# Will this change to a Trainium2 kernel pass its check?

The kernel runs 3 model parts in a row (unet, mamba780, pythia1b) on the 8 cores of one Trainium2 chip. It is written with Tile and Bass and kept as a source tree under src/, which a build step joins into one file. The check builds it, runs it in the instruction-level simulator with the race detector on, and compares the outputs with a reference. The source before the change passes.

## The change

~~~diff
--- a/src/common/order.py
+++ b/src/common/order.py
@@ -38,9 +38,13 @@
     def open(self, name):
         counts = self.sets[self.turn % SETS]
         self.turn += 1
-        done, s = {}, Section(counts)
+        done, s, nc = {}, Section(counts), self.tc.nc
         with self.tc.tile_critical(name=name, done=done):
             yield s
+            for c, engine in zip(counts, (nc.tensor, nc.scalar, nc.vector, nc.gpsimd)):
+                if c.n in c.early and c.tensors:
+                    c.hold(engine)
+                    c.up(engine.nop())
             for c in counts:
                 for n, tensors in sorted({**c.early, **({c.n: c.early.get(c.n, []) + c.tensors} if c.n else {})}.items()):
                     done[(c.sem, n)] = views(tensors)
--- a/src/mamba/prep.py
+++ b/src/mamba/prep.py
@@ -42,19 +42,20 @@
                         line.up(V.tensor_scalar(out=h[:, t, :], in0=src, scalar1=gain, scalar2=None, op0=ALU.mult))
                     else:
                         line.up(A.activation(out=h[:, t, :], in_=src, func=ACT.Copy, scale=gain))
-                    line.done(h)
+            if b >= 3:
+                line.done(h)
         s.pool.hold(V)
         for i in range(3):
             s.dve.hold(T, s.dve.up(V.tensor_scalar(out=dg[:, i, :], in0=a["eye"][:, :], scalar1=rs[:, i : i + 1], scalar2=None, op0=ALU.mult)))
             ins = T.matmul(a.bank[SCALE][:, 128 * i : 128 * i + 128], lhsT=a["ones32"][:, :], rhs=dg[:, i, :], start=True, stop=True)
         s.pe.hold(V, s.pe.up(ins))
         s.dve.up(V.tensor_copy(out=R[:, :], in_=a.bank[SCALE][:, 0:POS]))
+        s.dve.done(R, rs)
         s.pe.hold(V, kept)
         tail = a.half(RES)[:, 0:320].rearrange("p (c t) -> p c t", t=32)
         s.dve.up(V.tensor_copy(out=res[:, 0:10, :], in_=tail[:, :, 8:32]))
         s.dve.up(V.tensor_copy(out=res[:, 10:12, :], in_=tail[:, 0:2, 8:32]))
-        s.pool.owns(rs)
-        s.dve.owns(R, dg, rs, res, a["eye"], junk, ss)
+        s.dve.owns(dg, res, a["eye"], junk, ss)
         s.pe.owns(dg, a["ones32"])
         s.all_own(*y0, col, ident, *a.bank[0:7])
 def wrap(k):
--- a/src/mamba/rows.py
+++ b/src/mamba/rows.py
@@ -30,5 +30,6 @@
             s.dve.up(V.scalar_tensor_tensor(
                 out=y1s[:, i, :], in0=total[:, i, :], scalar=tot[:, 24 + i : 25 + i], in1=y0[:, bass.ds(pid * GROUP, GROUP)], op0=ALU.mult, op1=ALU.add))
             s.dve.owns(y0)
-        s.dve.owns(tot, total, y1s)
+        s.dve.done(y1s)
+        s.dve.owns(tot, total)
 
--- a/src/mamba/tail.py
+++ b/src/mamba/tail.py
@@ -25,8 +25,8 @@
         s.pe.hold(V, s.pe.up(ins))
         s.dve.up(V.tensor_copy(out=pay[:, 0:N], in_=bank[:, 0:N]))
         s.dve.up(V.tensor_copy(out=squares(pay[:, :]), in_=bank[:, N : N + SQ]))
+        s.dve.done(pay)
         s.pe.owns(y2, yg, wo, ones)
-        s.dve.owns(pay)
         s.all_own(bank)
 def finish(k, fill):
     nc, a = k.nc, k.arena
@@ -51,7 +51,8 @@
         s.dve.up(V.tensor_tensor(out=xp[:, 0:12, :], in0=mid[:, :, :], in1=res[:, :, :], op=ALU.add))
         s.dve.chain(V)
         s.dve.up(V.tensor_copy(out=xp[:, 12:16, :], in_=xp[:, 0:4, :]))
+        s.dve.done(xp)
         s.pe.owns(a["ident"])
-        s.dve.owns(xp, mid, res)
+        s.dve.owns(mid, res)
         s.all_own(pays, tot, bank)
 
--- a/src/pythia/attend.py
+++ b/src/pythia/attend.py
@@ -56,8 +56,9 @@
         s.dve.chain(V)
         s.pe.hold(V, mixed)
         up(V.tensor_tensor(out=mix[:, :, :], in0=t[:, :, :], in1=out[:, 0 : PART * B].rearrange("p (n b) -> p n b", b=B), op=ALU.add))
+        s.dve.done(mix)
         fill(s, 2)
         s.pe.owns(q, keys, v, a["one"], a["eye"], ident, ones)
-        s.dve.owns(q, key, a["py.vn"], t, mix, ident)
+        s.dve.owns(q, key, a["py.vn"], t, ident)
         s.all_own(kq, sT, nm, tot, e, p, pT, dg, score, line, turned, new, out)
 
--- a/src/pythia/finish.py
+++ b/src/pythia/finish.py
@@ -20,9 +20,10 @@
             e, line = (A, s.act) if h else (V, s.dve)
             s.pe.hold(e, done)
             line.up((A.copy if h else V.tensor_copy)(out=rows[:, 1024 * h : 1024 * h + 1024], in_=half[0:B, :]))
+            line.done(rows)
         s.pe.owns(ident, every)
-        s.act.owns(rows, a.bank[TURN[1]])
-        s.dve.owns(rows, a["py.xb"], a.bank[TURN[0]])
+        s.act.owns(a.bank[TURN[1]])
+        s.dve.owns(a["py.xb"], a.bank[TURN[0]])
         s.pe.owns(*(a.bank[b] for b in TURN))
         s.all_own(y, bank)
 
--- a/src/pythia/mlp.py
+++ b/src/pythia/mlp.py
@@ -21,9 +21,10 @@
         s.dve.up(V.tensor_tensor(out=pre[:, :, :], in0=bank[:, 0 : UP * B].rearrange("p (n b) -> p n b", b=B), in1=bias, op=ALU.add))
         s.dve.hold(A)
         s.act.up(A.activation(out=hid[:, :, :], in_=pre[:, :, :], func=ACT.Gelu_apprx_tanh))
+        s.act.done(hid)
         s.pe.owns(w, hm, bank)
         s.dve.owns(pre, bank, a["py.col"])
-        s.act.owns(pre, hid)
+        s.act.owns(pre)
 def outputs(k):
     nc, a = k.nc, k.arena
     T, V, mix, hid, wo, wd, part = nc.tensor, nc.vector, a["py.mix"], a["py.hid"], a["py.wo"], [a["py.wdown0"], a["py.wdown1"]], a["py.part"]
@@ -37,6 +38,7 @@
                 ins = T.matmul(out, lhsT=wo[:, t, cols], rhs=mix[:, t, :], start=False, stop=t == PART - 1)
         s.pe.hold(V, s.pe.up(ins))
         s.dve.up(V.tensor_copy(out=part[:, :, :].rearrange("p n b -> p (n b)"), in_=bank[:, 0 : IN * B]))
+        s.dve.done(part)
         s.pe.owns(mix, hid, wo, *wd, bank)
-        s.dve.owns(part, bank)
+        s.dve.owns(bank)
 
--- a/src/pythia/norm.py
+++ b/src/pythia/norm.py
@@ -37,14 +37,16 @@
         s.pool.up(P.tensor_tensor(out=cm[:, :, :], in0=c[:, :, :], in1=over("g_m"), op=ALU.mult))
         s.pool.chain(P)
         s.pool.up(P.tensor_tensor(out=hm[:, :, :], in0=cm[:, :, :], in1=over("b_m"), op=ALU.add))
+        s.pool.done(hm)
         s.dve.chain(V)
         up(V.tensor_tensor(out=xb[:, :, :], in0=c[:, :, :], in1=over("g_a"), op=ALU.mult))
         s.dve.chain(V)
         up(V.tensor_tensor(out=ha[:, :, :], in0=xb[:, :, :], in1=over("b_a"), op=ALU.add))
+        s.dve.done(ha)
         s.pe.owns(xp, x2, ones, bank)
         s.act.owns(var, bank)
-        s.pool.owns(col, c, cm, hm)
-        s.dve.owns(xp, x2, mean, var, c, xb, ha, col, bank)
+        s.pool.owns(col, c, cm)
+        s.dve.owns(xp, x2, mean, var, c, xb, col, bank)
 def residual(k):
     nc, a = k.nc, k.arena
     P, xb, col = nc.gpsimd, a["py.xb"], a["py.col"]
--- a/src/pythia/qkv.py
+++ b/src/pythia/qkv.py
@@ -24,16 +24,18 @@
         turned = s.pe.up(T.matmul(a.bank[ROPE[0]][:, 0:B], lhsT=rope[:, :], rhs=q[:, 0, :], start=True, stop=True))
         s.pe.hold(A, turned)
         s.act.up(A.copy(out=q[:, 0, :], in_=a.bank[ROPE[0]][:, 0:B]))
+        s.act.done(q)
         s.dve.hold(T)
         turned = s.pe.up(T.matmul(a.bank[ROPE[1]][:, 0:B], lhsT=rope[:, :], rhs=key[:, 0, :], start=True, stop=True))
         s.pe.hold(V, turned)
         s.dve.up(V.tensor_copy(out=key[:, 0, :], in_=a.bank[ROPE[1]][:, 0:B]))
+        s.dve.done(key)
         s.pe.hold(V, project(a["py.wv"], VAL))
         for n in range(PART):
             bias = at("b_v")[0] + n
             s.dve.up(V.tensor_scalar(out=vn[:, n, :], in0=a.bank[VAL][:, B * n : B * n + B], scalar1=col[:, bias : bias + 1], scalar2=None, op0=ALU.add))
         s.pe.owns(ha, a["py.wq"], a["py.wk"], a["py.wv"], rope)
-        s.act.owns(a["py.bq"], q, a.bank[Q], a.bank[ROPE[0]])
-        s.dve.owns(col, key, vn, a.bank[K], a.bank[VAL], a.bank[ROPE[1]])
-        s.pe.owns(q, key, *(a.bank[b] for b in (Q, K, VAL) + ROPE))
+        s.act.owns(a["py.bq"], a.bank[Q], a.bank[ROPE[0]])
+        s.dve.owns(col, vn, a.bank[K], a.bank[VAL], a.bank[ROPE[1]])
+        s.pe.owns(*(a.bank[b] for b in (Q, K, VAL) + ROPE))
 
~~~

## Review

The change moves tiles from owns to done on several engine lines. What do Count.done, early, owns, hold and up do in src/common/order.py?

~~~text
$ cat -n src/common/order.py | sed -n '1,80p'
1	from contextlib import contextmanager
2	SETS = 6
3	LINES = ("pe", "act", "dve", "pool", "aux")
4	def views(tensors):
5	    return [t[:] for t in {t.name: t for t in tensors}.values()]
6	class Count:
7	    def __init__(self, tc, name):
8	        self.sem, self.n, self.tensors, self.early = tc.alloc_semaphore(name), 0, [], {}
9	    def up(self, ins, by=1):
10	        ins.then_inc(self.sem, by)
11	        self.n += by
12	        return self.n
13	    def hold(self, engine, n=None):
14	        n = self.n if n is None else n
15	        if n > 0:
16	            engine.wait_ge(self.sem, n)
17	    def owns(self, *tensors):
18	        self.tensors += tensors
19	    def done(self, *tensors):
20	        self.early.setdefault(self.n, []).extend(tensors)
21	    def chain(self, engine):
22	        self.hold(engine)
23	class Section:
24	    def __init__(self, counts):
25	        for c in counts:
26	            c.n, c.tensors, c.early = 0, [], {}
27	        self.pe, self.act, self.dve, self.pool, self.aux = counts
28	        self.rows, self.values, self.sums = [], [], []
29	    def all_own(self, *tensors):
30	        for c in (self.pe, self.act, self.dve, self.pool, self.aux):
31	            if c.n:
32	                c.owns(*tensors)
33	class Sections:
34	    def __init__(self, tc):
35	        self.tc, self.turn = tc, 0
36	        self.sets = [[Count(tc, f"{line}{i}") for line in LINES] for i in range(SETS)]
37	    @contextmanager
38	    def open(self, name):
39	        counts = self.sets[self.turn % SETS]
40	        self.turn += 1
41	        done, s = {}, Section(counts)
42	        with self.tc.tile_critical(name=name, done=done):
43	            yield s
44	            for c in counts:
45	                for n, tensors in sorted({**c.early, **({c.n: c.early.get(c.n, []) + c.tensors} if c.n else {})}.items()):
46	                    done[(c.sem, n)] = views(tensors)
~~~

Lines 19 to 46 of src/common/order.py show that done files tiles at the current count and owns at the final count. Which pages and lines of docs describe tile_critical and its done map?

~~~text
$ grep -rnE 'tile_critical|done=' docs
(library or docs, not printed)
~~~

docs/trainium-docs/programming-models/02-tile.md describes tile_critical and its done map from line 118 on. What does that page require of a tile under several keys?

~~~text
$ cat -n docs/trainium-docs/programming-models/02-tile.md | sed -n '114,176p'
(library or docs, not printed)
~~~

The change moves the done call of src/mamba/prep.py under a condition. What is the order of writes and counts in the whole section ma.prep?

~~~text
$ cat -n src/mamba/prep.py | sed -n '1,80p'
1	from concourse import mybir
2	from src.common.norm import rsqrt
3	from src.mamba.config import CH, EPS, POS
4	from src.mamba.plan import G_A
5	ALU = mybir.AluOpType
6	ACT = mybir.ActivationFunctionType
7	RES, SCALE = 5, 6
8	CUT = 768
9	def run(k):
10	    nc, a = k.nc, k.arena
11	    T, A, V = nc.tensor, nc.scalar, nc.vector
12	    y0, h, ss, rs, R, dg, junk, col, res, ident = [a[f"y0.{i}"] for i in range(3)], *(a["ma." + n] for n in ("h", "ss", "rs", "R", "dg", "junk", "col", "res")), a["ident"]
13	    with k.sections.open("ma.prep") as s:
14	        for i in range(3):
15	            s.act.chain(A)
16	            s.act.up(A.activation(out=junk[:, 0:CUT], in_=y0[i][:, 0:CUT], func=ACT.Square, accum_out=ss[:, i, 0:1]))
17	            s.act.chain(A)
18	            s.act.up(A.activation(out=junk[:, 0:256], in_=y0[i][:, 0:256], func=ACT.Square, accum_out=ss[:, i, 1:2]))
19	            x = y0[i][:, CUT:1280]
20	            s.dve.chain(V)
21	            s.dve.up(V.scalar_tensor_tensor(out=junk[:, CUT:1280], in0=x, scalar=1.0, in1=x, op0=ALU.mult, op1=ALU.mult, accum_out=ss[:, i, 2:3]))
22	            for c in range(10):
23	                at = 384 * (c % 2) + 128 * i
24	                ins = T.transpose(out=a.half(c // 2)[:, at : at + 128], in_=y0[i][:, 128 * c : 128 * c + 128], identity=ident[:, :])
25	        turned = s.pe.up(ins)
26	        for c in range(10):
27	            ins = T.transpose(out=a.half(RES)[:, 32 * c : 32 * c + 32], in_=y0[2][96:128, 128 * c : 128 * c + 128], identity=ident[96:128, 96:128])
28	        kept = s.pe.up(ins)
29	        s.act.hold(V)
30	        s.dve.chain(V)
31	        s.dve.up(V.tensor_reduce(out=rs[:, :], in_=ss[:, :, :], axis=mybir.AxisListType.X, op=ALU.add))
32	        s.dve.hold(nc.gpsimd)
33	        rsqrt(k, s, rs[:, :], rs[:, :], EPS, 1.0 / CH)
34	        for b in (0, 1, 2, 3, 4):
35	            e, line = (V, s.dve) if b % 2 else (A, s.act)
36	            s.pe.hold(e, turned)
37	            for c in (2 * b, 2 * b + 1):
38	                src = a.half(b)[:, 384 * (c % 2) : 384 * (c % 2) + POS]
39	                for t in (c, c + 10) if c < 2 else (c,):
40	                    gain = col[:, G_A + t : G_A + t + 1]
41	                    if b % 2:
42	                        line.up(V.tensor_scalar(out=h[:, t, :], in0=src, scalar1=gain, scalar2=None, op0=ALU.mult))
43	                    else:
44	                        line.up(A.activation(out=h[:, t, :], in_=src, func=ACT.Copy, scale=gain))
45	                    line.done(h)
46	        s.pool.hold(V)
47	        for i in range(3):
48	            s.dve.hold(T, s.dve.up(V.tensor_scalar(out=dg[:, i, :], in0=a["eye"][:, :], scalar1=rs[:, i : i + 1], scalar2=None, op0=ALU.mult)))
49	            ins = T.matmul(a.bank[SCALE][:, 128 * i : 128 * i + 128], lhsT=a["ones32"][:, :], rhs=dg[:, i, :], start=True, stop=True)
50	        s.pe.hold(V, s.pe.up(ins))
51	        s.dve.up(V.tensor_copy(out=R[:, :], in_=a.bank[SCALE][:, 0:POS]))
52	        s.pe.hold(V, kept)
53	        tail = a.half(RES)[:, 0:320].rearrange("p (c t) -> p c t", t=32)
54	        s.dve.up(V.tensor_copy(out=res[:, 0:10, :], in_=tail[:, :, 8:32]))
55	        s.dve.up(V.tensor_copy(out=res[:, 10:12, :], in_=tail[:, 0:2, 8:32]))
56	        s.pool.owns(rs)
57	        s.dve.owns(R, dg, rs, res, a["eye"], junk, ss)
58	        s.pe.owns(dg, a["ones32"])
59	        s.all_own(*y0, col, ident, *a.bank[0:7])
60	def wrap(k):
61	    with k.sections.open("ma.wrap") as s:
62	        for i in range(3):
63	            y0 = k.arena[f"y0.{i}"]
64	            s.pool.up(k.nc.gpsimd.tensor_copy(out=y0[:, 1280:1536], in_=y0[:, 0:256]))
65	            s.pool.owns(y0)
~~~

By 02-tile.md, a tile listed under more than one key of done counts as finished once every one of those values is reached; in ma.prep h is written by scalar for b 4 and by vector for b 3 last. In src/pythia/qkv.py, which accesses of q, key and vn remain after the new done points?

~~~text
$ cat -n src/pythia/qkv.py | sed -n '1,45p'
1	from concourse import mybir
2	from src.pythia.config import B, IN, PART, SCALE
3	from src.pythia.plan import at
4	ALU = mybir.AluOpType
5	ACT = mybir.ActivationFunctionType
6	Q, K, VAL, ROPE = 0, 1, 2, (3, 4)
7	def run(k):
8	    nc, a = k.nc, k.arena
9	    T, A, V, ha, q, key, vn, rope, col = nc.tensor, nc.scalar, nc.vector, a["py.ha"], a["py.q"], a["py.k"], a["py.vn"], a["rope"], a["py.col"]
10	    with k.sections.open("py.qkv") as s:
11	        def project(w, bank):
12	            for n in range(PART):
13	                for t in range(IN):
14	                    ins = T.matmul(a.bank[bank][:, B * n : B * n + B], lhsT=w[:, t, 128 * n : 128 * n + 128], rhs=ha[:, t, :], start=t == 0, stop=t == IN - 1)
15	            return s.pe.up(ins)
16	        s.pe.hold(A, project(a["py.wq"], Q))
17	        for n in range(PART):
18	            s.act.up(A.activation(out=q[:, n, :], in_=a.bank[Q][:, B * n : B * n + B], func=ACT.Identity, bias=a["py.bq"][:, n : n + 1], scale=SCALE))
19	        s.pe.hold(V, project(a["py.wk"], K))
20	        for n in range(PART):
21	            bias = at("b_k")[0] + n
22	            s.dve.up(V.tensor_scalar(out=key[:, n, :], in0=a.bank[K][:, B * n : B * n + B], scalar1=col[:, bias : bias + 1], scalar2=None, op0=ALU.add))
23	        s.act.hold(T)
24	        turned = s.pe.up(T.matmul(a.bank[ROPE[0]][:, 0:B], lhsT=rope[:, :], rhs=q[:, 0, :], start=True, stop=True))
25	        s.pe.hold(A, turned)
26	        s.act.up(A.copy(out=q[:, 0, :], in_=a.bank[ROPE[0]][:, 0:B]))
27	        s.dve.hold(T)
28	        turned = s.pe.up(T.matmul(a.bank[ROPE[1]][:, 0:B], lhsT=rope[:, :], rhs=key[:, 0, :], start=True, stop=True))
29	        s.pe.hold(V, turned)
30	        s.dve.up(V.tensor_copy(out=key[:, 0, :], in_=a.bank[ROPE[1]][:, 0:B]))
31	        s.pe.hold(V, project(a["py.wv"], VAL))
32	        for n in range(PART):
33	            bias = at("b_v")[0] + n
34	            s.dve.up(V.tensor_scalar(out=vn[:, n, :], in0=a.bank[VAL][:, B * n : B * n + B], scalar1=col[:, bias : bias + 1], scalar2=None, op0=ALU.add))
35	        s.pe.owns(ha, a["py.wq"], a["py.wk"], a["py.wv"], rope)
36	        s.act.owns(a["py.bq"], q, a.bank[Q], a.bank[ROPE[0]])
37	        s.dve.owns(col, key, vn, a.bank[K], a.bank[VAL], a.bank[ROPE[1]])
38	        s.pe.owns(q, key, *(a.bank[b] for b in (Q, K, VAL) + ROPE))
~~~

The change places hid and part under early counts in src/pythia/mlp.py. Which engines access hid and part inside the two sections, and in what order?

~~~text
$ cat -n src/pythia/mlp.py | sed -n '1,45p'
1	from concourse import mybir
2	from src.pythia.config import B, EARLY, IN, PART, UP
3	from src.pythia.plan import at
4	ALU = mybir.AluOpType
5	ACT = mybir.ActivationFunctionType
6	HID, OUT = 5, 6
7	PARTS = ((0, 3), (3, 8), (8, 8))
8	def hidden(k, s, part):
9	    nc, a = k.nc, k.arena
10	    T, A, V, w, hm, pre, hid = nc.tensor, nc.scalar, nc.vector, a["py.wup"], a["py.hm"], a["py.pre"], a["py.hid"]
11	    bank = a.bank[HID]
12	    for n in range(*PARTS[part]):
13	        for t in range(IN):
14	            ins = T.matmul(bank[:, B * n : B * n + B], lhsT=w[:, t, 128 * n : 128 * n + 128], rhs=hm[:, t, :], start=t == 0, stop=t == IN - 1)
15	    if part == 1:
16	        hidden.made = s.pe.up(ins)
17	    if part == 2:
18	        first, last = at("b_up")
19	        bias = a["py.col"][:, first:last].unsqueeze(2).to_broadcast([128, UP, B])
20	        s.pe.hold(V, hidden.made)
21	        s.dve.up(V.tensor_tensor(out=pre[:, :, :], in0=bank[:, 0 : UP * B].rearrange("p (n b) -> p n b", b=B), in1=bias, op=ALU.add))
22	        s.dve.hold(A)
23	        s.act.up(A.activation(out=hid[:, :, :], in_=pre[:, :, :], func=ACT.Gelu_apprx_tanh))
24	        s.pe.owns(w, hm, bank)
25	        s.dve.owns(pre, bank, a["py.col"])
26	        s.act.owns(pre, hid)
27	def outputs(k):
28	    nc, a = k.nc, k.arena
29	    T, V, mix, hid, wo, wd, part = nc.tensor, nc.vector, a["py.mix"], a["py.hid"], a["py.wo"], [a["py.wdown0"], a["py.wdown1"]], a["py.part"]
30	    bank = a.bank[OUT]
31	    with k.sections.open("py.outputs") as s:
32	        for n in range(IN):
33	            out, cols = bank[:, B * n : B * n + B], slice(128 * n, 128 * n + 128)
34	            for t in range(UP):
35	                T.matmul(out, lhsT=wd[t >= EARLY][:, t - EARLY * (t >= EARLY), cols], rhs=hid[:, t, :], start=t == 0, stop=False)
36	            for t in range(PART):
37	                ins = T.matmul(out, lhsT=wo[:, t, cols], rhs=mix[:, t, :], start=False, stop=t == PART - 1)
38	        s.pe.hold(V, s.pe.up(ins))
39	        s.dve.up(V.tensor_copy(out=part[:, :, :].rearrange("p n b -> p (n b)"), in_=bank[:, 0 : IN * B]))
40	        s.pe.owns(mix, hid, wo, *wd, bank)
41	        s.dve.owns(part, bank)
~~~

The change marks rows inside a loop over two engines in src/pythia/finish.py. Do both engines' last writes of rows stand under their own done value there?

~~~text
$ cat -n src/pythia/finish.py | sed -n '1,40p'
1	from concourse import mybir
2	from src.pythia.config import B, IN
3	ALU = mybir.AluOpType
4	SUM, TURN = 0, (1, 2)
5	def run(k):
6	    nc, a = k.nc, k.arena
7	    T, A, V, ident, y, rows, every = nc.tensor, nc.scalar, nc.vector, a["ident"], a["py.y"], a["py.rowsout"], a["py.all"]
8	    with k.sections.open("py.finish") as s:
9	        bank = a.bank[SUM]
10	        for r in range(8):
11	            ins = T.matmul(bank[:, 0 : IN * B], lhsT=ident[:, :], rhs=every[:, r, :], start=r == 0, stop=r == 7)
12	        s.pe.hold(V, s.pe.up(ins))
13	        s.dve.up(V.tensor_tensor(out=y[:, :, :], in0=bank[:, 0 : IN * B].rearrange("p (n b) -> p n b", b=B), in1=a["py.xb"][:, :, :], op=ALU.add))
14	        s.dve.hold(T)
15	        for h in (0, 1):
16	            half = a.half(TURN[h])
17	            for n in range(8):
18	                ins = T.transpose(out=half[0:B, 128 * n : 128 * n + 128], in_=y[:, 8 * h + n, :], identity=ident[:, :])
19	            done = s.pe.up(ins)
20	            e, line = (A, s.act) if h else (V, s.dve)
21	            s.pe.hold(e, done)
22	            line.up((A.copy if h else V.tensor_copy)(out=rows[:, 1024 * h : 1024 * h + 1024], in_=half[0:B, :]))
23	        s.pe.owns(ident, every)
24	        s.act.owns(rows, a.bank[TURN[1]])
25	        s.dve.owns(rows, a["py.xb"], a.bank[TURN[0]])
26	        s.pe.owns(*(a.bank[b] for b in TURN))
27	        s.all_own(y, bank)
~~~

The lines read put each new mark after its own engine's last write of the tile: q and key after their copies at qkv.py 26 and 30, rows and part likewise. Hazards left: a final count raised by another engine or a DMA, raw semaphore users, engine arms. Where are sem, aux, Switch, If or by= used?

~~~text
$ grep -rnE '\.sem\b|\.aux|Switch|\.If\(|For_i|by=|\.nop\(|wait_ge|then_inc|, 16\)|\.n\b' src
src/pythia/norm.py:32:        scaled = s.act.n
src/schedule.py:64:    warm(k, "warm5", 16)
src/common/stream.py:18:            done = {(sem, 16): [tensor[:]] + ([self.gate[:]] if self.gate is not None else [])}
src/common/stream.py:20:                self._begin().dma_start(out=view, in_=src).then_inc(sem, 16)
src/common/stream.py:28:                q.dma_start(out=view, in_=src).then_inc(sem, 16)
src/common/order.py:8:        self.sem, self.n, self.tensors, self.early = tc.alloc_semaphore(name), 0, [], {}
src/common/order.py:9:    def up(self, ins, by=1):
src/common/order.py:10:        ins.then_inc(self.sem, by)
src/common/order.py:11:        self.n += by
src/common/order.py:12:        return self.n
src/common/order.py:14:        n = self.n if n is None else n
src/common/order.py:16:            engine.wait_ge(self.sem, n)
src/common/order.py:20:        self.early.setdefault(self.n, []).extend(tensors)
src/common/order.py:26:            c.n, c.tensors, c.early = 0, [], {}
src/common/order.py:27:        self.pe, self.act, self.dve, self.pool, self.aux = counts
src/common/order.py:30:        for c in (self.pe, self.act, self.dve, self.pool, self.aux):
src/common/order.py:31:            if c.n:
src/common/order.py:45:                for n, tensors in sorted({**c.early, **({c.n: c.early.get(c.n, []) + c.tensors} if c.n else {})}.items()):
src/common/order.py:46:                    done[(c.sem, n)] = views(tensors)
src/unet/norm.py:43:    ready = dve.n
src/unet/attend.py:25:                s.aux.hold(T)
src/unet/qkv.py:34:    s.aux.up(A.dma_start(out=q3[:, :], in_=kq3[64:128, bass.ds(k.apid % 2 * 256, 256)]), 16)
src/unet/qkv.py:44:    s.aux.owns(kq3, q3)
~~~

The list shows up is called with 16 for aux alone, at src/unet/qkv.py 34. Where in lib/concourse is nop defined?

~~~text
$ grep -rnE 'def (keepalive_|clobber_)?nop\b|def then_inc|def wait_ge' lib/concourse
(library or docs, not printed)
~~~

Left open is what rsqrt does inside ma.prep. What does src/common/norm.py show for it, and which counts does it raise?

~~~text
$ grep -rnE . src/common/norm.py
1:from concourse import mybir
2:ALU = mybir.AluOpType
3:ACT = mybir.ActivationFunctionType
4:def rsqrt(k, s, out, src, eps, scale=1.0):
5:    P = k.nc.gpsimd
6:    n, w = out.shape[0], out.free_size()
7:    s.pool.up(P.tensor_scalar(out=out, in0=src, scalar1=scale, scalar2=eps, op0=ALU.mult, op1=ALU.add))
8:    s.pool.chain(P)
9:    power = k.arena["power"]
10:    s.pool.owns(power)
11:    return s.pool.up(P.tensor_tensor(out=out, in0=out, in1=power[0:n, 0:w], op=ALU.pow))
12:def rsqrt_act(k, s, out, src, scale):
13:    A, eps = k.nc.scalar, k.arena["eps5"]
14:    s.act.up(A.activation(out=out, in_=src, func=ACT.Ln, bias=eps[0 : out.shape[0], :], scale=scale))
15:    s.act.chain(A)
16:    s.act.owns(eps)
17:    return s.act.up(A.activation(out=out, in_=out, func=ACT.Exp, scale=-0.5))
~~~

Another open point is whether each counter is raised by its own engine, since the nop goes to that engine. Which lines in src call up on act, dve, pool and pe with a foreign engine, or call dma_start?

~~~text
$ grep -rnE '(act\.up\((V|P|T|nc\.(vector|gpsimd|tensor|sync))|dve\.up\((A|P|T|nc\.(scalar|gpsimd|tensor|sync))|pool\.up\((A|V|T|nc\.(scalar|vector|tensor|sync))|pe\.up\((A|V|P|nc\.(scalar|vector|gpsimd|sync))|dma_start)' src
src/mamba/layer.py:26:    k.nc.sync.dma_start(out=outs[1][:, :].rearrange("(i p) c -> p i c", p=128), in_=k.arena["ma.y1"][:, :, :])
src/pythia/layer.py:16:    k.nc.sync.dma_start(out=outs[2][:, :], in_=k.arena["py.rowsout"][:, :])
src/common/stream.py:20:                self._begin().dma_start(out=view, in_=src).then_inc(sem, 16)
src/common/stream.py:28:                q.dma_start(out=view, in_=src).then_inc(sem, 16)
src/unet/layer.py:32:        k.nc.sync.dma_start(out=outs[0][128 * i : 128 * i + 128, :], in_=k.arena[f"y0.{i}"][:, 0:1280])
src/unet/qkv.py:34:    s.aux.up(A.dma_start(out=q3[:, :], in_=kq3[64:128, bass.ds(k.apid % 2 * 256, 256)]), 16)
~~~

The grep pointed to lib/concourse/bass_primitives_rust.pyi lines 174 to 206 for nop and wait_ge; src/common/norm.py showed that rsqrt raises the pool count with a last write of rs before the pool wait at prep.py 46. What does nop return?

~~~text
$ cat -n lib/concourse/bass_primitives_rust.pyi | sed -n '165,222p'
(library or docs, not printed)
~~~

The stub shows that nop returns a BassInstruction. Does the changed kernel pass the check, given no firing hazard on the lines read?

## Verdict

1. The change moves tiles from the final count to marks after their last access, and adds a wait on the own count plus a counted nop where a mark meets the final count and the line still owns tensors. Before, everything in owns was released at the final count.
2. Early release: q has its matmul read before the copy at qkv.py 26, which waits for it; key likewise at 30. Within the section that writes it, hid is last touched at mlp.py 23, part at 39.
3. Two writers: h ends with b 3 on vector and b 4 on scalar, rows with one half each. Both marks are kept, and by 02-tile.md such a tile is finished only once both values are reached.
4. rs: gpsimd writes it in rsqrt, vector waits at prep.py 46, and the mark follows the reads at 48. The dropped s.pool.owns(rs) is covered by that wait.
5. Counts: the nop waits for the count already reached, so it cannot satisfy an early wait; the body adds exactly the new largest value. Of the section counts only aux takes a DMA increment, and the zip leaves aux out.
6. Blocking: the nop stands last on its engine in the body and waits for that engine's own earlier increments, so likely no cycle forms.
7. The greatest risk is a false early value; on the lines read each is true.

Forecast: passes.

## The check

~~~text
tile_stack_unet_mamba780_pythia1b.py: 43 modules, 1684 lines
Relative error of output 0 in the simulator: 3.511e-03
Relative error of output 1 in the simulator: 5.358e-03
Relative error of output 2 in the simulator: 5.969e-03
1 passed
~~~

## What the pass rests on

The check passed with relative errors of 3.511e-03, 5.358e-03 and 5.969e-03, so no hazard fired. The change's safety rests on each mark standing after the accesses of its tile that it is to cover. Does the race detector object once the pay mark in src/mamba/tail.py stands between the two copies into pay?

The place of s.dve.done(pay) in ma.partial guards the second copy into pay, the squares part. The mark takes the vector count at its place, and Tile makes the gather of ma.pay in src/mamba/layer.py wait for that value. With the mark one line earlier, the value is 1 instead of 2, and the second copy is no longer covered. The gather should then read pay while vector still writes the squares, with nothing to order the two.

~~~diff
--- a/src/mamba/tail.py
+++ b/src/mamba/tail.py
@@ -24,8 +24,8 @@
                 ins = T.matmul(bank[:, TAIL * n : TAIL * n + TAIL], lhsT=wo[:, m, 128 * n : 128 * n + 128], rhs=yg[:, m, last], start=m == 0, stop=m == VAL - 1)
         s.pe.hold(V, s.pe.up(ins))
         s.dve.up(V.tensor_copy(out=pay[:, 0:N], in_=bank[:, 0:N]))
+        s.dve.done(pay)
         s.dve.up(V.tensor_copy(out=squares(pay[:, :]), in_=bank[:, N : N + SQ]))
-        s.dve.done(pay)
         s.pe.owns(y2, yg, wo, ones)
         s.all_own(bank)
 def finish(k, fill):
~~~

A data race: the race detector likely stops the run with RaceCondition on ma.pay, between the second vector copy and the read by the gather's send.

~~~text
tile_stack_unet_mamba780_pythia1b.py: 43 modules, 1684 lines
E   concourse.bass_interp.WorkerRaceCondition: Worker process crashed during simulation: 6 (exit code 1), 7 (exit code 1), 8 (exit code 1)
E   Worker 7 raised bass_rust.RaceCondition: Single-core race (core 6)
E   READ(timed_kernel/ma_pay_234) without proper synchronization with prior op WRITE(timed_kernel/ma_pay_234) which is DVE instruction #209, but this READ is only synchronized with DVE instructions through #208.
E   Prior Instruction I-2326 : DVE TensorCopy out=[dt.float32@timed_kernel/ma_pay_234_set+144:[[171, 128], [1, 27]]] in=[dt.float32@bank3_set+288:[[512, 128], [1, 27]]]  update:S[dve2]++1 layer=timed_kernel
E   Current Instruction I-2332 :  PL RemoteDMABroadcastHostgenTriggerAnt wait:S[monotonic_255]>=R[Pool_monotonic_255_cnt] out=[dt.int32@timed_kernel/ma_pays_235_set:[[1368, 128], [1, 1368]]] in=[dt.int32@timed_kernel/ma_pay_234_set:[[171, 128], [1, 171]]] contiguous_bytes=684 remote_sem=143 remote_sem_name=collective_4_88 local_sem_update=SyncUpdate(sync_type='semaphore', id=149, ant_name='DMAHOSTGEN2_88', update_mode='sem-add-imm', update_value=16, update_reg=None) src_stride_d=0 src_stride_i=262144 src_stride_j=0 dst_stride_s=684 dst_stride_i=262144 dst_stride_j=0 dim_i=128 dim_j=1 dst_shared=False cce=0 cce_dtype=0 replica_group_size=8 port_peer_only=False  layer=timed_kernel
E   Prior WRITE AP: PhysicalAccessPattern(ap=[[171, 128], [1, 27]], offset=144, dtype=dt.float32, dynamic_ap_info=None, memref='timed_kernel/ma_pay_234', memsetref='timed_kernel/ma_pay_234_set', shape_register=None, bass_ap=None)
E   Current READ AP: PhysicalAccessPattern(ap=[[171, 128], [1, 171]], offset=0, dtype=dt.int32, dynamic_ap_info=None, memref='timed_kernel/ma_pay_234', memsetref='timed_kernel/ma_pay_234_set', shape_register=None, bass_ap=None)
E   Shadow view of prior WRITE:1586
E   Shadow view of current READ:1611
E   Prior Instruction Traceback:
E     File "test_sim_stack_unet_mamba780_pythia1b.py", line 1161, in test_tile_stack_unet_mamba780_pythia1b
E       _rtest()
E     File "test_sim_stack_unet_mamba780_pythia1b.py", line 867, in test_tile_stack_unet_mamba780_pythia1b
E       _ret = tile_stack_unet_mamba780_pythia1b_kernel(tc, ins, outs)
E     File "src/main.py:16, in tile_stack_unet_mamba780_pythia1b_kernel
E       schedule__run(tc, ins, outs)
E     File "src/schedule.py:72, in schedule__run
E       mamba_layer__share(k)
E     File "src/mamba/layer.py:12, in mamba_layer__share
E       mamba_tail__partial(k)
E     File "src/mamba/tail.py:28, in mamba_tail__partial
E       s.dve.up(V.tensor_copy(out=mamba_tail__squares(pay[:, :]), in_=bank[:, mamba_tail__N : mamba_tail__N + mamba_tail__SQ]))
E   Current Instruction Traceback:
E     File "test_sim_stack_unet_mamba780_pythia1b.py", line 1161, in test_tile_stack_unet_mamba780_pythia1b
E       _rtest()
E     File "test_sim_stack_unet_mamba780_pythia1b.py", line 867, in test_tile_stack_unet_mamba780_pythia1b
E       _ret = tile_stack_unet_mamba780_pythia1b_kernel(tc, ins, outs)
E     File "src/main.py:16, in tile_stack_unet_mamba780_pythia1b_kernel
E       schedule__run(tc, ins, outs)
E     File "src/schedule.py:72, in schedule__run
E       mamba_layer__share(k)
E     File "src/mamba/layer.py:14, in mamba_layer__share
E       common_exchange__gather(k.tc, (a["ma.pays"][:, :, :].bitcast(words), a["ma.pay"][:, :].bitcast(words), "R p n -> S p R n", None))
E     File "src/common/exchange.py:6, in common_exchange__gather
E       counts = [cc.remote_dma_broadcast_einops(dst, src, remote_sem=sem, repeat=pattern, sizes=sizes) for sem, (dst, src, pattern, sizes) in zip(cc.sems, parts)]
E     File "concourse/tile.py", line 989, in remote_dma_broadcast_einops
E     File "concourse/bass.py", line 830, in remote_dma_broadcast_einops
E   caused by RuntimeError: in instruction I-2332: OpDebugInfo(OpDebugInfoData { op_name: None, tensorizer_id: None, filename: Some("tile_stack_unet_mamba780_pythia1b.py"), lineno: Some(219), bass_funcname: Some("common_exchange__gather"), kernel_name: Some("test_tile_stack_unet_mamba780_pythia1b:timed_kernel"), 
E   (The other workers' errors are in this exception's `raised`, and on stderr.)
1 failed
~~~

## Why

In src/mamba/tail.py, s.dve.done(pay) follows both vector copies into ma.pay, so the value listed for it on the section's vector semaphore is 2, and the changed kernel passed. With the mark between the copies the value was 1, and core 6 stopped with RaceCondition: the gather's read of ma.pay was synchronized with vector instructions only through #208, while the copy of the squares was #209. That move also left no mark at the final count 2, so src/common/order.py added no vector nop there; the message names the uncovered copy. The other marks, the removed owns entries and the nops elsewhere were not tested apart. In these runs, ma.pay held when its listed vector count included both copies and raced when it included only the first.

Read before the verdict: src/common/order.py:1-80, docs/trainium-docs/programming-models/02-tile.md:114-176, src/mamba/prep.py:1-80, src/pythia/qkv.py:1-45, src/pythia/mlp.py:1-45, src/pythia/finish.py:1-40, lib/concourse/bass_primitives_rust.pyi:165-222.
